# Will this change to a Trainium2 kernel pass its check?

The kernel runs 3 model parts in a row (fastc, vitl, phimoe) on the 8 cores of one Trainium2 chip. It is written with Tile and Bass and kept as a source tree under src/, which a build step joins into one file. The check builds it, runs it in the instruction-level simulator with the race detector on, and compares the outputs with a reference. The source before the change passes.

## The change

~~~diff
--- a/src/vitl/last.py
+++ b/src/vitl/last.py
@@ -20,16 +20,21 @@
         dve.wait(pe.did(last))
         kept = dve.did(nc.vector.tensor_scalar(h.last_x[:, :], x, h.flag[:, 0:1], None, ALU.mult))
         own.up(1)
-        pe.wait(hid)
-        share = m.arena.bank(6)[:, 128:384]
-        for k in range(8):
-            for j in range(4):
-                last = nc.tensor.matmul(share[:, ROWS * k : ROWS * k + ROWS], lhsT=v.down[0][:, j, k:1024:8], rhs=h.last_hid[:, j, :], start=j == 0, stop=j == 3)
-        dve.wait(pe.did(last), kept)
+        share, ended = m.arena.bank(6)[:, 128:384], []
+        def second():
+            pe.wait(hid)
+            for k in range(8):
+                for j in range(4):
+                    last = nc.tensor.matmul(share[:, ROWS * k : ROWS * k + ROWS], lhsT=v.down[0][:, j, k:1024:8], rhs=h.last_hid[:, j, :], start=j == 0, stop=j == 3)
+                    if k < 7 or j < 3:
+                        yield
+            ended.append(pe.did(last))
+        own.up(4, between=second())
+        dve.wait(*ended, kept)
         made = dve.did(nc.vector.scalar_tensor_tensor(h.share[:, :], share, 1 / SLOPE, h.last_x[:, :], ALU.mult, ALU.add))
-        done.at(pe.now(), v.xb, h.ident32, v.down[0], h.last_hid, m.arena.pairs[3])
+        done.at(ended[0], v.xb, h.ident32, v.down[0], h.last_hid, m.arena.pairs[3])
         done.at(hid, h.last_hid, v.b_up, m.arena.pairs[3])
         done.at(made, h.last_x, h.flag, h.share, m.arena.pairs[3])
-        own.up(15)
+        own.up(11)
         own.end()
 
--- a/src/vitl/mlp.py
+++ b/src/vitl/mlp.py
@@ -13,7 +13,7 @@
     def use(self, tick, *tensors):
         for t in tensors:
             self.used[tick[0], id(t)] = tick, t
-    def up(self, n, hT={}):
+    def up(self, n, hT={}, between=iter(())):
         m, v, nc = self.m, self.v, self.m.nc
         for t in range(self.t, self.t + n):
             b, w = self.banks.take(), v.up[t // 8]
@@ -21,6 +21,7 @@
             for i, k in enumerate(in_turn(8)):
                 m.pe.wait(hT.get(k))
                 last = nc.tensor.matmul(ps, lhsT=w[:, k, t % 8 * 128 : t % 8 * 128 + 128], rhs=v.hT[:, k, :], start=i == 0, stop=i == 7)
+                next(between, None)
             ready = m.pe.did(last)
             m.act.wait(ready)
             self.made[t] = m.act.did(nc.scalar.activation(out=v.hid[t // 8][:, t % 8, :], in_=ps, func=ACT.Silu, scale=SLOPE, bias=v.b_up[:, t : t + 1]))
~~~

## Review

The diff interleaves the second product of last.py with own.up(4) through a generator passed as between. What are own, done and bank 6 in src/vitl/last.py, and what stands before and after the changed lines?

~~~text
$ cat -n src/vitl/last.py | sed -n '1,60p'
1	from src.common.engines import section
2	from src.common.names import ACT, ALU
3	from src.phimoe.config import LAST, ROWS
4	from src.vitl.config import SLOPE
5	def last_mlp(m, v, h, own):
6	    nc, pe, act, dve, rows = m.nc, m.pe, m.act, m.dve, slice(LAST, LAST + ROWS)
7	    with section(m, "vl_last") as done:
8	        own.begin(done)
9	        ps = [m.arena.bank(6)[:, ROWS * j : ROWS * j + ROWS] for j in range(4)]
10	        for j in range(4):
11	            for k in range(8):
12	                last = nc.tensor.matmul(ps[j], lhsT=v.up[0][:, k, 128 * j : 128 * j + 128], rhs=h.last_got[:, k, :], start=k == 0, stop=k == 7)
13	        act.wait(pe.did(last))
14	        for j in range(4):
15	            hid = act.did(nc.scalar.activation(out=h.last_hid[:, j, :], in_=ps[j], func=ACT.Silu, scale=SLOPE, bias=v.b_up[:, j : j + 1]))
16	        done.at(pe.now(), h.last_got, v.up[0])
17	        x = m.arena.bank(7)[:, 0:256]
18	        for k in range(8):
19	            last = nc.tensor.transpose(x[:, ROWS * k : ROWS * k + ROWS], v.xb[rows, k:1024:8], h.ident32[rows, rows])
20	        dve.wait(pe.did(last))
21	        kept = dve.did(nc.vector.tensor_scalar(h.last_x[:, :], x, h.flag[:, 0:1], None, ALU.mult))
22	        own.up(1)
23	        pe.wait(hid)
24	        share = m.arena.bank(6)[:, 128:384]
25	        for k in range(8):
26	            for j in range(4):
27	                last = nc.tensor.matmul(share[:, ROWS * k : ROWS * k + ROWS], lhsT=v.down[0][:, j, k:1024:8], rhs=h.last_hid[:, j, :], start=j == 0, stop=j == 3)
28	        dve.wait(pe.did(last), kept)
29	        made = dve.did(nc.vector.scalar_tensor_tensor(h.share[:, :], share, 1 / SLOPE, h.last_x[:, :], ALU.mult, ALU.add))
30	        done.at(pe.now(), v.xb, h.ident32, v.down[0], h.last_hid, m.arena.pairs[3])
31	        done.at(hid, h.last_hid, v.b_up, m.arena.pairs[3])
32	        done.at(made, h.last_x, h.flag, h.share, m.arena.pairs[3])
33	        own.up(15)
34	        own.end()
~~~

Those lines show own as an argument, done as the section "vl_last", and up(1) then up(15) around the second product in bank 6. The diff names between in src/vitl/mlp.py: how do begin, up and end take banks, order the engines and compute ready there?

~~~text
$ cat -n src/vitl/mlp.py | sed -n '1,70p'
1	from src.common.engines import Banks, section
2	from src.common.names import ACT, ALU
3	from src.common.norms import in_turn
4	from src.vitl.config import PIECES, SLOPE
5	class Own:
6	    def __init__(self, m, v):
7	        self.m, self.v, self.t, self.piece, self.k = m, v, 0, 0, 0
8	    def begin(self, done, banks=(0, 1, 2, 3)):
9	        self.done, self.banks, self.made, self.used = done, Banks(self.m, banks), {}, {}
10	    def end(self):
11	        for tick, tensor in self.used.values():
12	            self.done.at(tick, tensor)
13	    def use(self, tick, *tensors):
14	        for t in tensors:
15	            self.used[tick[0], id(t)] = tick, t
16	    def up(self, n, hT={}):
17	        m, v, nc = self.m, self.v, self.m.nc
18	        for t in range(self.t, self.t + n):
19	            b, w = self.banks.take(), v.up[t // 8]
20	            ps = m.arena.bank(b)[:, 0:128]
21	            for i, k in enumerate(in_turn(8)):
22	                m.pe.wait(hT.get(k))
23	                last = nc.tensor.matmul(ps, lhsT=w[:, k, t % 8 * 128 : t % 8 * 128 + 128], rhs=v.hT[:, k, :], start=i == 0, stop=i == 7)
24	            ready = m.pe.did(last)
25	            m.act.wait(ready)
26	            self.made[t] = m.act.did(nc.scalar.activation(out=v.hid[t // 8][:, t % 8, :], in_=ps, func=ACT.Silu, scale=SLOPE, bias=v.b_up[:, t : t + 1]))
27	            self.banks.give(b, self.made[t])
28	            self.use(ready, w, v.hT, m.arena.pairs[b // 2])
29	            self.use(self.made[t], v.hid[t // 8], v.b_up, m.arena.pairs[b // 2])
30	        self.t += n
31	    def down(self, n):
32	        m, v, nc = self.m, self.v, self.m.nc
33	        for i in range(n):
34	            (first, width, b), k = PIECES[self.piece], self.k
35	            ps, pair = m.arena.bank(b)[:, 0:width], m.arena.pairs[b // 2]
36	            m.pe.wait(self.made.get(k), None if k else self.banks.free.get(b))
37	            last = nc.tensor.matmul(ps, lhsT=v.hid[k // 8][:, k % 8, :], rhs=v.down[k // 8][:, k % 8, first : first + width], start=k == 0, stop=k == 31)
38	            self.k = (k + 1) % 32
39	            if k % 8 == 7 or i == n - 1:
40	                ready = m.pe.did(last)
41	                self.use(ready, v.hid[k // 8], v.down[k // 8], pair)
42	            if k == 31:
43	                m.dve.wait(ready)
44	                y1 = v.y1[self.piece]
45	                made = m.dve.did(nc.vector.scalar_tensor_tensor(y1[:, :], ps, 1 / SLOPE, v.xb[:, first : first + width], ALU.mult, ALU.add))
46	                self.use(made, y1, v.xb, pair)
47	                self.piece += 1
48	def rest(m, v, own, n):
49	    with section(m, "vl_rest") as done:
50	        own.begin(done)
51	        own.down(n)
52	        own.end()
~~~

The imports of src/vitl/last.py bring section from src/common/engines.py, and the diff calls did, wait and now on pe. Where are these defined, and in which file do the engines' counters lie?

~~~text
$ grep -rnE 'def (did|wait|now|section|at|take|free|in_turn|bank)\b|^class ' src/common
src/common/arena.py:4:class Arena:
src/common/arena.py:10:    def at(self, name, shape, dtype):
src/common/arena.py:22:    def bank(self, i):
src/common/engines.py:2:class Line:
src/common/engines.py:5:    def did(self, ins):
src/common/engines.py:9:    def wait(self, *ticks):
src/common/engines.py:17:    def now(self):
src/common/engines.py:19:class Done:
src/common/engines.py:22:    def at(self, tick, *tensors):
src/common/engines.py:26:def section(m, name):
src/common/engines.py:42:class Banks:
src/common/engines.py:45:    def take(self):
src/common/stream.py:7:class Batch:
src/common/stream.py:17:class Stream:
src/common/machine.py:7:class Machine:
src/common/consts.py:3:class Consts:
src/common/columns.py:2:class Columns:
src/common/attention.py:4:class Attention:
src/common/exchange.py:5:class Opened:
src/common/norms.py:2:class Norm:
src/common/norms.py:49:def in_turn(tiles, alone=False):
src/common/norms.py:52:class Turner:
~~~

The grep points to src/common/engines.py, lines 2 to 45, for did, wait, now, section and Banks, while mlp.py line 24 takes ready from the last product after the inserted next(). How does did count an instruction that is no longer the newest on its engine, and what does wait skip?

~~~text
$ cat -n src/common/engines.py | sed -n '1,60p'
1	from contextlib import contextmanager
2	class Line:
3	    def __init__(self, sem, engine):
4	        self.engine, self.sem, self.n, self.seen = engine, sem, 0, {}
5	    def did(self, ins):
6	        ins.then_inc(self.sem, 1)
7	        self.n += 1
8	        return self, self.n
9	    def wait(self, *ticks):
10	        for tick in ticks:
11	            if tick is None:
12	                continue
13	            line, n = tick
14	            if self.seen.get(line, 0) < n:
15	                self.engine.wait_ge(line.sem, n)
16	                self.seen[line] = n
17	    def now(self):
18	        return self, self.n
19	class Done:
20	    def __init__(self):
21	        self.pe, self.act, self.dve, self.pool, self.more = [], [], [], [], {}
22	    def at(self, tick, *tensors):
23	        line, n = tick
24	        self.more.setdefault((line.sem, n), []).extend(tensors)
25	@contextmanager
26	def section(m, name):
27	    lines = {"pe": m.pe, "act": m.act, "dve": m.dve, "pool": m.pool}
28	    for line in lines.values():
29	        line.n, line.seen = 0, {}
30	    done, table = Done(), {}
31	    with m.tc.tile_critical(name=name, done=table):
32	        yield done
33	        for key, line in lines.items():
34	            tensors = getattr(done, key)
35	            assert line.n > 0 or not tensors, (name, key)
36	            if line.n:
37	                table.setdefault((line.sem, line.n), []).extend(whole(t) for t in tensors)
38	        for key, tensors in done.more.items():
39	            table.setdefault(key, []).extend(whole(t) for t in tensors)
40	def whole(t):
41	    return t[(slice(None),) * len(t.shape)]
42	class Banks:
43	    def __init__(self, m, banks):
44	        self.m, self.banks, self.turn, self.free = m, banks, 0, {}
45	    def take(self):
46	        b = self.banks[self.turn % len(self.banks)]
47	        self.turn += 1
48	        self.m.pe.wait(self.free.get(b))
49	        return b
50	    def give(self, b, tick):
51	        self.free[b] = tick
~~~

Lines 5 to 8 show did numbering ticks by call order while then_inc sits on the given instruction. Ended[0] is numbered before ready of the last up tile, yet its product is issued after. Whether that bites depends on in_turn(8), which grep placed in src/common/norms.py: how many values does it give, and who else passes through up?

~~~text
$ grep -rnE 'def in_turn|return .*alone|\.up\(|last_mlp|Line\(|alone|\.last_hid|\.share\b' src
src/vitl/last.py:5:def last_mlp(m, v, h, own):
src/vitl/last.py:15:            hid = act.did(nc.scalar.activation(out=h.last_hid[:, j, :], in_=ps[j], func=ACT.Silu, scale=SLOPE, bias=v.b_up[:, j : j + 1]))
src/vitl/last.py:22:        own.up(1)
src/vitl/last.py:27:                last = nc.tensor.matmul(share[:, ROWS * k : ROWS * k + ROWS], lhsT=v.down[0][:, j, k:1024:8], rhs=h.last_hid[:, j, :], start=j == 0, stop=j == 3)
src/vitl/last.py:29:        made = dve.did(nc.vector.scalar_tensor_tensor(h.share[:, :], share, 1 / SLOPE, h.last_x[:, :], ALU.mult, ALU.add))
src/vitl/last.py:30:        done.at(pe.now(), v.xb, h.ident32, v.down[0], h.last_hid, m.arena.pairs[3])
src/vitl/last.py:31:        done.at(hid, h.last_hid, v.b_up, m.arena.pairs[3])
src/vitl/last.py:32:        done.at(made, h.last_x, h.flag, h.share, m.arena.pairs[3])
src/vitl/last.py:33:        own.up(15)
src/vitl/project.py:54:        own.up(12, dict(enumerate(ticks)))
src/schedule.py:21:from src.vitl.last import last_mlp
src/schedule.py:73:        last_mlp(m, v, h, own)
src/common/machine.py:16:            Line(self.tc.alloc_semaphore("did_" + n), e) for n, e in (("pe", self.nc.tensor), ("act", self.nc.scalar), ("dve", self.nc.vector), ("pool", self.nc.gpsimd)))
src/common/norms.py:49:def in_turn(tiles, alone=False):
src/common/norms.py:51:    return list(range(tiles)) if alone else [k for j in range(half) for k in (half + j, j)]
src/common/norms.py:81:    def scaled(self, out, tiles, gain, bias, func=ACT.Identity, alone=False):
src/common/norms.py:84:            by_act = i == 0 or alone or func != ACT.Identity
src/phimoe/rows.py:5:    return to_all(h.shares[:, :, :], h.share[:, :], "R p f -> S p R f")
src/phimoe/rows.py:15:    own.up(1)
src/phimoe/rows.py:25:    own.up(2)
src/phimoe/rows.py:34:    own.up(1)
src/phimoe/state.py:22:        self.last_hid = at("ph_last_hid", [128, 4, ROWS], BF16)
src/phimoe/state.py:24:        self.share = at("ph_share", [128, 8 * ROWS], BF16)
src/fastc/conv.py:71:            hT.append(turner.scaled(f.hT[:, g, :, :], 4, lambda k: f.cols("g_c", k), lambda k: f.cols("b_c", k), alone=g == 0))
src/fastc/ffn.py:35:            hT.append(turner.scaled(f.hT[:, g, :, :], 4, lambda k: f.cols("g_" + tag, k), lambda k: f.cols("b_" + tag, k), alone=g == 0))
src/fastc/qkv.py:41:            return turner.scaled(f.hT[:, g, :, :], 4, lambda k: f.cols("g_a", k), lambda k: f.cols("b_a", k), alone=g == 0)
~~~

The grep shows line 51 of src/common/norms.py interleaving half + j with j, and the pe line in src/common/machine.py line 16 using one semaphore. What is half at line 50, so that the number of next() steps in up(4) against the 32 products in last.py can be settled?

~~~text
$ cat -n src/common/norms.py | sed -n '46,54p'
46	        return [first, self.apply(m, 1, x1, eps)]
47	    def own(self):
48	        return [self.stats, self.mv, self.rstd]
49	def in_turn(tiles, alone=False):
50	    half = tiles // 2
51	    return list(range(tiles)) if alone else [k for j in range(half) for k in (half + j, j)]
52	class Turner:
53	    def __init__(self, m, done, home, rows, p=None):
54	        self.m, self.done, self.home, self.rows, self.p, self.free = m, done, home, rows, p or slice(0, 128), {}
~~~

The pe line shares one semaphore made by alloc_semaphore in src/common/machine.py line 16; where do the libraries define then_inc and the race detector?

~~~text
$ grep -rnE 'def then_inc|semaphore race|data race|SemaphoreRace|DataRace|race detect' lib/concourse
(library or docs, not printed)
~~~

Half is 4, so line 51 of norms.py lists 8 values and up(4) makes 4 x 8 = 32 next() steps: the last share product follows the last up product. The grep points to lib/concourse/race_detector.pyi, line 42. What does the detector name there as a race?

~~~text
$ cat -n lib/concourse/race_detector.pyi | sed -n '1,80p'
(library or docs, not printed)
~~~

Lines 44 to 49 of the stub name PsumBankConflict, a RaceCondition that covers, among other cases, two engines using one PSUM bank in the same 32-partition quadrant without an order, reads included. Section passes the done table to tile_critical (engines.py line 31). Where does the library read the done table?

~~~text
$ grep -rnE 'def tile_critical|done=|\bdone\b.*(semaphore|increment|count|tile_critical)|tile_critical.*done' lib/concourse/tile.py
(nothing)
~~~

Nothing printed for lib/concourse/tile.py, so that path did not show where the done table is read. What do the pages say about the done table of tile_critical and about then_inc?

~~~text
$ grep -rnE 'tile_critical|then_inc' docs
(library or docs, not printed)
~~~

The grep points to docs/trainium-docs/programming-models/02-tile.md, lines 118 to 143, where Tile puts no wait between one body instruction and another, and to the tensor-engine page, lines 405 to 427, on the order in which matmuls end. What does Tile check in a done table: is a count that a tile's last use exceeds refused at build?

~~~text
$ cat -n docs/trainium-docs/programming-models/02-tile.md | sed -n '116,172p'
(library or docs, not printed)
~~~

The page asks for true values, and the compile stops where Tile can count that the increments of the body do not come to the largest value listed; the change moves increments within the section and leaves their number as it was. The hazard is the Vector read of share against the last product, one tick late. Arena, found in src/common/arena.py line 4: does bank(6) share bytes with banks 0 to 3?

~~~text
$ cat -n src/common/arena.py | sed -n '1,30p'
1	from src.common.memory import FIXED_AT, PLAN, RING_AT, SLAB, SLOT, verify
2	from src.common.names import BF16, F32
3	BANK = 512
4	class Arena:
5	    def __init__(self, nc):
6	        self.nc, self.sizes = nc, {}
7	        self.base = (nc.sbuf_base + 31) // 32 * 32
8	        self.slab = nc.alloc_sbuf_tensor("slab", [128, SLAB // 4], F32)
9	        self.pairs = [nc.alloc_psum_tensor(f"banks{2 * i}{2 * i + 1}", [128, 2, BANK], F32) for i in range(4)]
10	    def at(self, name, shape, dtype):
11	        size = 4 if dtype == F32 else 2
12	        for n in shape[1:]:
13	            size *= n
14	        self.sizes[name] = size
15	        return self.nc.alloc_sbuf_tensor_at(name, shape, dtype, offset=self.base + PLAN[name][0])
16	    def on(self, name, shape, dtype, offset):
17	        assert RING_AT <= offset < FIXED_AT + SLOT
18	        return self.nc.alloc_sbuf_tensor_at(name, shape, dtype, offset=self.base + offset)
19	    def check(self):
20	        assert self.sizes.keys() == PLAN.keys(), self.sizes.keys() ^ PLAN.keys()
21	        verify(self.sizes)
22	    def bank(self, i):
23	        return self.pairs[i // 2][:, i % 2, :]
24	    def bank16(self, i):
25	        return self.bank(i).bitcast(BF16)
~~~

The answer is no: arena.py lines 9 and 22 to 23 place bank 6 in pairs[3], apart from the up banks 0 to 3 in pairs[0] and pairs[1]. The tick swap in engines.py lines 5 to 8 stays open as the deciding hazard. Does the check confirm that the Vector read of share races with the last product?

## Verdict

1. The change issues one share product after each up product of four up tiles. in_turn(8) lists 8 values (norms.py 49-51), so the 4 x 8 = 32 steps issue all 32 share products; the last follows the fourth tile's last up product.
2. Bank overlap is closed: share is in bank 6, pairs[3] (arena.py 9, 22-23); up uses banks 0-3 (mlp.py 8). The read of last_hid and the reuse of bank 6 stay behind pe.wait(hid), issued before the first share product. That wait needs only activations issued earlier, so no cycle arises there.
3. Tick order fires. did (engines.py 5-8) numbers by call order. The generator calls pe.did on the last share product and gets N; up then calls pe.did on its own last product (mlp.py 24) and gets N+1. On the engine the up product stands first, so it raises the semaphore to N and the share product raises it to N+1.
4. Before, did followed directly on the last share product, so N was true. Now dve.wait(ended[0]) opens on the up product, and scalar_tensor_tensor reads share while the last share product may still write it. kept is Vector's own tick, for the write of last_x, and orders no PE product. Tile puts no wait between these two instructions of the section's body.
5. ready, N+1, still covers the up tile for Activation. The done entry at N is early too, but the largest count is unchanged, so no refusal is likely. The unordered read and write weigh most: data race.

Forecast: data race.

## The check

~~~text
tile_stack_fastc_vitl_phimoe.py: 39 modules, 2026 lines
E   concourse.bass_interp.WorkerRaceCondition: Worker process crashed during simulation: 1 (exit code 1), 2 (exit code 1), 3 (exit code 1), 4 (exit code 1), 5 (exit code 1), 7 (exit code 1), 8 (exit code 1)
E   Worker 1 raised bass_rust.PsumBankConflict: PSUM bank conflict (core 0): DVE READ(banks67) and the earlier PE WRITE(banks67) both use PSUM bank 6, partitions 0-31, and nothing orders them: the earlier instruction is PE instruction #1516 and engine DVE is only synchronized with PE instructions through #1515. Two engines may not access one 2048-byte PSUM bank within the same 32-partition quadrant at the same time, reads included and whether or not their bytes overlap (here partitions 0-127 on PE and 0-127 on DVE): the bank is one single-ported RAM per partition and the hardware does not arbitrate. On trn2 the NEFF runs to completion and NRT reports TRAINIUM_NC_ERROR_TYPE_PSUM_COLLISION (NRT_EXEC_COMPLETED_WITH_ERR, code 1004), a colliding read can return corrupted data and a colliding Activation or DVE write is mostly dropped; measured for every pairing of a PE write, an Activation read or write and a DVE read or write in one block, clean across quadrants and across banks. Order the two with a semaphore wait, or put them on different banks. (neuron-cc's scheduler fences such pairs,
E   Prior Instruction I-4454 :  PE Matmult out=[dt.float32@banks67_set+352:[[1024, 128], [1, 32]]] in=[dt.bfloat16@timed_kernel/ph_last_hid_236_set+96:[[128, 128], [1, 32]], dt.bfloat16@timed_kernel/vl_down0_215_set+3079:[[8192, 128], [8, 128]]] start_tensor_calc=False stop_tensor_calc=True tile_size=(128, 128) tile_position=(0, 0)  update:S[did_pe]++1 layer=timed_kernel
E   Current Instruction I-4459 : DVE TensorScalarPtr wait:S[did_dve]>=284 out=[dt.bfloat16@timed_kernel/ph_share_238_set:[[256, 128], [1, 256]]] in=[dt.float32@banks67_set+128:[[1024, 128], [1, 256]], 0.5875440658049353, dt.float32@timed_kernel/ph_last_x_237_set:[[256, 128], [1, 256]]] op0=AluOpType.mult reverse0=False op1=AluOpType.add reverse1=False apply_transpose=False is_tensor_scalar_addr=False is_scalar_tensor_tensor=True is_tensor_tensor_scan=False negate_second_output=False  update:S[did_dve]++1 layer=timed_kernel
E   Prior WRITE AP: PhysicalAccessPattern(ap=[[1024, 128], [1, 32]], offset=352, dtype=dt.float32, dynamic_ap_info=None, memref='banks67', memsetref='banks67_set', shape_register=None, bass_ap=None)
E   Current READ AP: PhysicalAccessPattern(ap=[[1024, 128], [1, 256]], offset=128, dtype=dt.float32, dynamic_ap_info=None, memref='banks67', memsetref='banks67_set', shape_register=None, bass_ap=None)
E   Prior Instruction Traceback:
E     File "test_sim_stack_fastc_vitl_phimoe.py", line 1161, in test_tile_stack_fastc_vitl_phimoe
E       _rtest()
E     File "test_sim_stack_fastc_vitl_phimoe.py", line 867, in test_tile_stack_fastc_vitl_phimoe
E       _ret = tile_stack_fastc_vitl_phimoe_kernel(tc, ins, outs)
E     File "src/main.py:12, in tile_stack_fastc_vitl_phimoe_kernel
E       schedule__run(common_machine__Machine(tc, ins, outs))
E     File "src/schedule.py:109, in schedule__run
E       schedule__phimoe(m, v, h, schedule__vitl(m, f, v, h, stream, y0_all))
E     File "src/schedule.py:73, in schedule__vitl
E       vitl_last__last_mlp(m, v, h, own)
E     File "src/vitl/last.py:32, in vitl_last__last_mlp
E       own.up(4, between=second())
E     File "src/vitl/mlp.py:24, in up
E       next(between, None)
E     File "src/vitl/last.py:28, in second
E       last = nc.tensor.matmul(share[:, phimoe_config__ROWS * k : phimoe_config__ROWS * k + phimoe_config__ROWS], lhsT=v.down[0][:, j, k:1024:8], rhs=h.last_hid[:, j, :], start=j == 0, stop=j == 3)
E   Current Instruction Traceback:
E     File "test_sim_stack_fastc_vitl_phimoe.py", line 1161, in test_tile_stack_fastc_vitl_phimoe
E       _rtest()
E     File "test_sim_stack_fastc_vitl_phimoe.py", line 867, in test_tile_stack_fastc_vitl_phimoe
E       _ret = tile_stack_fastc_vitl_phimoe_kernel(tc, ins, outs)
E     File "src/main.py:12, in tile_stack_fastc_vitl_phimoe_kernel
E       schedule__run(common_machine__Machine(tc, ins, outs))
E     File "src/schedule.py:109, in schedule__run
E       schedule__phimoe(m, v, h, schedule__vitl(m, f, v, h, stream, y0_all))
E     File "src/schedule.py:73, in schedule__vitl
E       vitl_last__last_mlp(m, v, h, own)
E     File "src/vitl/last.py:34, in vitl_last__last_mlp
E       made = dve.did(nc.vector.scalar_tensor_tensor(h.share[:, :], share, 1 / vitl_config__SLOPE, h.last_x[:, :], common_names__ALU.mult, common_names__ALU.add))
E   (The other workers' errors are in this exception's `raised`, and on stderr.)
1 failed
~~~

## Finding the cause

The check confirmed the race: Vector is synchronized with PE only through #1515, while #1516, the last share product, writes bank 6. The diff's mlp.py loop with next() behind the up product is the place to edit. Does issuing the share product ahead of the up product make the tick true?

The message names a PsumBankConflict on core 0: the Vector scalar_tensor_tensor (last.py, made) reads banks67, bank 6, while the PE product at offset 352, the last one of second(), may still write it; Vector is synchronized through #1515 and the writer is #1516. In up (mlp.py) the change put next(between, None) after each up product. The 32nd step therefore issues the last share product behind the fourth tile's last up product, yet its pe.did is called before up calls pe.did on that up product. Line.did (engines.py 5-8) hands out N to the share product and N+1 to the up product, while the engine raises did_pe to N at the up product. dve.wait(*ended, kept) thus opens one product early, and the done entry at ended[0] is early too.

~~~diff
--- a/src/vitl/mlp.py
+++ b/src/vitl/mlp.py
@@ -20,8 +20,8 @@
             ps = m.arena.bank(b)[:, 0:128]
             for i, k in enumerate(in_turn(8)):
                 m.pe.wait(hT.get(k))
+                next(between, None)
                 last = nc.tensor.matmul(ps, lhsT=w[:, k, t % 8 * 128 : t % 8 * 128 + 128], rhs=v.hT[:, k, :], start=i == 0, stop=i == 7)
-                next(between, None)
             ready = m.pe.did(last)
             m.act.wait(ready)
             self.made[t] = m.act.did(nc.scalar.activation(out=v.hid[t // 8][:, t % 8, :], in_=ps, func=ACT.Silu, scale=SLOPE, bias=v.b_up[:, t : t + 1]))
~~~

The check likely passes. The last share product is issued and numbered before the fourth tile's last up product, so call order and engine order of the increments agree, and Vector's wait covers every write to share. The interleaving of the two products remains.

~~~text
tile_stack_fastc_vitl_phimoe.py: 39 modules, 2026 lines
Relative error of output 0 in the simulator: 3.701e-03
Relative error of output 1 in the simulator: 4.550e-03
Relative error of output 2 in the simulator: 5.669e-03
1 passed
~~~

The fix was run again with one part left out at a time (lines of the changed kernel):
- src/vitl/mlp.py:23: needed; without it: E   IndexError: list index out of range
- src/vitl/mlp.py:24: needed; without it: E   concourse.bass_interp.WorkerRaceCondition: Worker process crashed during simulation: 1 (exit code 1), 2 (exit code 1), 3 (exit code 1), 5 (exit code 1), 6 (exit code 1), 7 (exit code 1), 8 (exit c

## Why

In src/common/engines.py, Line.did numbers ticks by call order, while the increment of did_pe sits on the instruction passed in. With next(between, None) behind each up product in src/vitl/mlp.py, the last share product was issued after the fourth tile's last up product, yet its pe.did came first. So dve.wait(*ended, kept) in src/vitl/last.py opened one product early: the check reported PsumBankConflict on bank 6 of banks67, Vector being synchronized with PE through #1515 and the write being #1516. Moving next() ahead of the up product, with nothing else changed, passed.

In these versions, the tick of the last share product covered it where pe.did calls followed issue order, and came one product early where it was issued after an up product but counted before it.

Read before the verdict: src/vitl/last.py:1-60, src/vitl/mlp.py:1-70, src/common/engines.py:1-60, src/common/norms.py:46-54, lib/concourse/race_detector.pyi:1-80, docs/trainium-docs/programming-models/02-tile.md:116-172, src/common/arena.py:1-30.
